# Will this change to a Trainium2 kernel pass its check?

The kernel runs 3 model parts in a row (internvit, dcn, santa) on the 8 cores of one Trainium2 chip. It is written with Tile and Bass and kept as a source tree under src/, which a build step joins into one file. The check builds it, runs it in the instruction-level simulator with the race detector on, and compares the outputs with a reference. The source before the change passes.

## The change

~~~diff
--- a/src/dcn/finish.py
+++ b/src/dcn/finish.py
@@ -49,10 +49,12 @@
         f.finish(t, p.y1, k.c.ident)
         f.finish(z, p.h2all, d.bn, d.bd3, k.stream.slot("d23"))
         keep(k, f, p, s.every1["A"], m)
-def run_rows(k, d, s, i, pair):
-    p = d.parts[i]
-    with k.flows.section("dcn_rows_" + p.name) as f:
-        if i == 1:
-            k.nc.scalar.preload_act_table_set(LOG_EXP)
-        f.finish(rows(k, f, d, p, [pair[:, b, :] for b in range(2)], s.every1[p.name]), pair, k.c.eps5)
+def run_others(k, d, s):
+    pp = k.arena.pp
+    with k.flows.section("dcn_rows") as f:
+        k.nc.scalar.preload_act_table_set(LOG_EXP)
+        c = rows(k, f, d, d.parts[2], [pp[3][:, 0, :]], s.every1["C"])
+        b = rows(k, f, d, d.parts[1], [pp[2][:, i, :] for i in range(2)], s.every1["B"])
+        f.finish(c, pp[3])
+        f.finish(b, pp[2], k.c.eps5)
 
--- a/src/internvit/enter.py
+++ b/src/internvit/enter.py
@@ -10,7 +10,6 @@
         k.stream.issue(f, "d1")
         turn, proj = Turn(k, f, v), Project(k, f, v)
         vbank = [pp[2][:, i, :].rearrange("p (b c) -> p b c", b=4) for i in range(2)]
-        proj.scale_weights()
         turn.block(2)
         turn.block(3)
         proj.lift()
@@ -61,7 +60,6 @@
         f.finish(proj.done[0, 1, 1], v.rsb)
         f.finish(proj.done["v", 1], v.rscol)
         f.finish(proj.const, v.head, v.tail, k.c.rest, k.c.turn)
-        f.finish(proj.scaled, v.gain, v.wraw)
         f.finish(turned, v.cols1, v.cols1b)
         f.finish(att.rowed, v.mneg, v.ws, v.pk1, k.c.ones, k.c.neg)
 
--- a/src/internvit/ln1.py
+++ b/src/internvit/ln1.py
@@ -18,11 +18,11 @@
     k.nc.scalar.preload_act_table_set(LOG_EXP)
     f.finish(k.late.load(f, f.act, k.sems.late), v.pk1)
     quarter(0)
-    k.spid = k.nc.sync.partition_id()
-    xl = f.load(f.sp, k.sems.own[0], v.xl[:], x[bass.ds(k.spid * P, P), :])
     weights = [f.load(f.sp, k.sems.w[b], v.wraw[:, b], ins[cfg.N + "w_" + n].rearrange("(p j) c -> p j c", p=P)) for b, n in enumerate("qkv")]
     for mark in weights:
         f.finish(mark, v.wraw)
+    k.spid = k.nc.sync.partition_id()
+    xl = f.load(f.sp, k.sems.own[0], v.xl[:], x[bass.ds(k.spid * P, P), :])
     for i in range(1, 4):
         quarter(i)
     pairs = x[0:384, :].rearrange("(n t) c -> t n c", t=2)
@@ -34,18 +34,23 @@
     with k.flows.section("vit_padding") as f:
         f.finish(f.dve.tick(k.nc.vector.memset(v.srall[:], 0.0)), v.srall)
         f.finish(f.dve.tick(k.nc.vector.memset(v.lift[:], 0.0)), v.lift)
-def statistics(k, v, between):
+def statistics(k, v, prepare):
     nc, c, pp = k.nc, k.c, k.arena.pp
     with k.flows.section("vit_statistics") as f:
         xl, e, weights = start_loads(k, f, v)
         fixed_parts(k, f, v)
         warm(k, pp[1][:, 0, :], 16)
+        turn = Turn(k, f, v)
+        f.pe.wait(v.loaded[0])
+        turn.block(0)
+        turn.block(1)
+        warm(k, pp[1][:, 0, :], 24)
         m = f.dve.tick(nc.vector.memset(v.bsel[:], 0.0))
         f.dve.wait(m, e)
         nc.vector.tensor_copy(v.gain[:], v.gb[:, 0, :])
-        m = f.dve.tick(nc.vector.tensor_copy(v.bsel[:, :, 3:6], v.gb[:, 1, :].unsqueeze(2).broadcast_to([P, cfg.KB, 3])))
-        f.finish(m, v.bsel, v.gain, v.gb, v.brow)
-        bsel = m
+        bsel = f.dve.tick(nc.vector.tensor_copy(v.bsel[:, :, 3:6], v.gb[:, 1, :].unsqueeze(2).broadcast_to([P, cfg.KB, 3])))
+        f.finish(bsel, v.bsel, v.gain, v.gb, v.brow)
+        prepare(f, bsel, *weights)
         f.dve.wait(statistics_of(k, f, v.st6, v.xl, 2, xl))
         m = aggregate(k, f, [v.mr[:, 0:2]], [v.st6[:]])
         f.act.wait(m)
@@ -58,12 +63,6 @@
         nc.vector.tensor_copy(v.t9[:, :, 2], v.mr[:])
         f.dve.wait(m)
         m = f.dve.tick(nc.vector.tensor_sub(v.t9[:, :, 1], v.mr[:], v.t9[:, :, 0]))
-        turn = Turn(k, f, v)
-        f.pe.wait(v.loaded[0])
-        turn.block(0)
-        turn.block(1)
-        warm(k, pp[1][:, 0, :], 24)
-        between(f, bsel, *weights)
         f.pe.wait(m)
         out = pp[2][0:ROWS, 0, 0:P]
         t = f.pe.tick(nc.tensor.matmul(out, v.t9[:].rearrange("p a b -> p (a b)"), c.ident[:], start=True, stop=True))
--- a/src/internvit/qkv.py
+++ b/src/internvit/qkv.py
@@ -1,16 +1,23 @@
 from src.internvit import config as cfg
 from src.internvit.ln1 import ROWS
 from src.common.pe import accumulate
-from src.common.types import ALU, P
+from src.common.types import ACT, ALU, P
 def lift_rows(k):
     return k.arena.pp[2][0:ROWS, 1, 0:384]
-def bias_rows(k, f, v, *ready):
+def prepare(k, f, v, bsel, *weights):
     nc, c, out = k.nc, k.c, lift_rows(k)
-    f.pe.wait(*ready)
+    f.pe.wait(bsel, *weights)
     for j in range(cfg.KB):
         nc.tensor.matmul(out, v.bsel[:, j, :], v.wraw[:, :, j, :], start=j == 0, stop=False)
     m = f.pe.tick(nc.tensor.matmul(out, c.pos[0:1, :], v.brow[0:1, :, :], start=False, stop=False))
     f.finish(m, v.wraw, v.bsel, v.brow, c.pos, k.arena.pp[2])
+    f.act.wait(bsel, *weights)
+    f.dve.wait(bsel, *weights)
+    for j in range(4):
+        a = nc.scalar.activation(v.ws[:, :, j, :], v.wraw[:, :, j, :], ACT.Identity, scale=v.gain[:, j : j + 1])
+        d = nc.vector.tensor_scalar(v.ws[:, :, 4 + j, :], v.wraw[:, :, 4 + j, :], v.gain[:, 4 + j : 5 + j], None, ALU.mult)
+    for m in (f.act.tick(a), f.dve.tick(d)):
+        f.finish(m, v.ws, v.wraw, v.gain)
 class Project:
     def __init__(self, k, f, v):
         self.k, self.f, self.v, self.done = k, f, v, {}
@@ -18,14 +25,8 @@
         self.halves = [rows[:, cfg.HALF * h : cfg.HALF * (h + 1)].rearrange("p (n t) -> p t n", t=2) for h in range(2)]
     def rows(self, half, b):
         return self.halves[half][:, b // 2, P * (b % 2) : P * (b % 2) + P]
-    def scale_weights(self):
-        f, v, nc = self.f, self.v, self.k.nc
-        for j in range(cfg.KB):
-            ins = nc.vector.tensor_scalar(v.ws[:, :, j, :], v.wraw[:, :, j, :], v.gain[:, j : j + 1], None, ALU.mult)
-        self.scaled = f.dve.tick(ins)
     def lift(self):
         f, v, nc, c, out = self.f, self.v, self.k.nc, self.k.c, lift_rows(self.k)
-        f.pe.wait(self.scaled)
         for j in range(cfg.KB):
             ins = nc.tensor.matmul(out, c.neg[:], v.ws[:, :, j, :], start=False, stop=j == cfg.KB - 1)
         m = f.pe.tick(ins)
@@ -48,7 +49,7 @@
     def heads(self, i, half, bank, xt, blocks=range(cfg.KB)):
         f, v, nc = self.f, self.v, self.k.nc
         s = slice(half * cfg.HALF, (half + 1) * cfg.HALF)
-        f.pe.wait(self.scaled, *xt)
+        f.pe.wait(*xt)
         for j in blocks:
             nc.tensor.matmul(bank, v.ws[:, i, j, :], v.xnT[:, j, s], start=j == 0, stop=False)
     def close(self, i, half, bank):
@@ -63,7 +64,7 @@
             self.done[i, half, h] = f.dve.tick(ins)
     def values(self, half, bank, xt, part):
         f, v, nc = self.f, self.v, self.k.nc
-        f.pe.wait(self.scaled, *xt, self.const)
+        f.pe.wait(*xt, self.const)
         for b in (2 * part, 2 * part + 1):
             p = half * 4 + b
             terms = [(v.xnT[:, j, p * P : (p + 1) * P], v.ws[:, 2, j, :]) for j in range(cfg.KB)]
--- a/src/santa/mlp.py
+++ b/src/santa/mlp.py
@@ -23,7 +23,7 @@
         f.pe.wait(c.summed)
         banks = [pp[i // 2][:, i % 2, :].rearrange("p (m q) -> p m q", m=2) for i in range(4)]
         hid = up(k, f, s, norm, banks, statistics, keep)
-        k.stream.issue(f, "sd3", norm.h[2])
+        k.stream.issue(f, "sd3", norm.h[6])
         blocks = s.yall[:].rearrange("p r m t -> p (r m) t")
         for i in range(2):
             m = f.dve.tick(nc.vector.tensor_copy(s.res[:, i : i + 1, :], blocks[:, bass.ds(k.pid + 8 * i, 1), :]))
--- a/src/schedule.py
+++ b/src/schedule.py
@@ -18,7 +18,7 @@
         internvit(k, line, v, m, d, s, att)
         tokens(k, line, m, d, s, dcn(k, line, m, d, s))
 def internvit(k, line, v, m, d, s, att):
-    ln1.statistics(k, v, lambda f, *ready: qkv.bias_rows(k, f, v, *ready))
+    ln1.statistics(k, v, lambda f, *ready: qkv.prepare(k, f, v, *ready))
     line.gather(v.srall[0 : ln1.ROWS], v.sr[0 : ln1.ROWS], "R p c -> S p R c")
     enter.run(k, v, att)
     enter.to_owners(line, v.mixa, v.gotA)
@@ -78,16 +78,15 @@
     vmlp.total_b(k, m)
     smlp.own_rows(k, s, m)
     line.to_first(own_rows(s, m, "B"))
-    finish.run_rows(k, d, s, 1, k.arena.pp[0])
-    line.to_first(rows(s, b))
-    for what in ("1A", "0A", "0B", "1B"):
+    for what in ("1A", "0A", "0B"):
         store(k, s, what)
     smlp.run_down(k, s)
     line.swap(s.got0, s.part0, "R p s t -> s p R t")
     line.swap(s.got1, s.part1, "R p s t -> s p R t")
-    finish.run_rows(k, d, s, 2, k.arena.pp[2])
-    line.to_first(rows(s, c))
-    store(k, s, "1C")
+    finish.run_others(k, d, s)
+    for p in (c, b):
+        line.to_first(rows(s, p))
+        store(k, s, "1" + p.name)
     for i in range(2):
         reduce(k, s, i)
         y2 = ((s.every2a[i], P, s.y2a[i]), (s.every2b[i], 64, s.y2b[i]))
~~~

## Review

The diff moves weight scaling into qkv.prepare and drops the waits on self.scaled in src/internvit/qkv.py. What do the first 80 lines of ln1.py show about which waits, banks and loads stand around the moved calls?

~~~text
$ cat -n src/internvit/ln1.py | sed -n '1,80p'
1	import concourse.bass as bass
2	from src.internvit import config as cfg
3	from src.common.norm import aggregate
4	from src.common.norm import statistics as statistics_of
5	from src.common.pe import warm
6	from src.common.types import ACT, LOG_EXP, P
7	ROWS = 9
8	DVE_COPIES = (3, 5)
9	def start_loads(k, f, v):
10	    ins, x, v.loaded = k.ins, k.ins[cfg.N + "x"], []
11	    def quarter(i):
12	        v.loaded.append(f.load(f.sp, k.sems.x[i], v.xs[i][:], x[256 * i : 256 * i + 256, :].rearrange("(p t) c -> p t c", t=2)))
13	        f.finish(v.loaded[i], v.xs[i])
14	    for i, n in enumerate(("g_a", "b_a")):
15	        f.load(f.act, k.sems.early, v.gb[:, i, :], ins[cfg.N + n].rearrange("(p j) -> p j", p=P))
16	    for b, n in enumerate("qkv"):
17	        e = f.load(f.act, k.sems.early, v.brow[0:1, b, :], ins[cfg.N + "b_" + n].rearrange("(o c) -> o c", o=1))
18	    k.nc.scalar.preload_act_table_set(LOG_EXP)
19	    f.finish(k.late.load(f, f.act, k.sems.late), v.pk1)
20	    quarter(0)
21	    k.spid = k.nc.sync.partition_id()
22	    xl = f.load(f.sp, k.sems.own[0], v.xl[:], x[bass.ds(k.spid * P, P), :])
23	    weights = [f.load(f.sp, k.sems.w[b], v.wraw[:, b], ins[cfg.N + "w_" + n].rearrange("(p j) c -> p j c", p=P)) for b, n in enumerate("qkv")]
24	    for mark in weights:
25	        f.finish(mark, v.wraw)
26	    for i in range(1, 4):
27	        quarter(i)
28	    pairs = x[0:384, :].rearrange("(n t) c -> t n c", t=2)
29	    for at, n, rows in ((0, 24, pairs[1]), (24, 24, pairs[0]), (48, 16, x[384:512, :]), (64, 64, x[512:1024, :])):
30	        own = f.load(f.sp, k.sems.own[1], v.xo[at : at + n, :], rows[bass.ds(k.spid * n, n), :])
31	    f.finish(own, v.xo)
32	    return xl, e, weights
33	def padding(k, v):
34	    with k.flows.section("vit_padding") as f:
35	        f.finish(f.dve.tick(k.nc.vector.memset(v.srall[:], 0.0)), v.srall)
36	        f.finish(f.dve.tick(k.nc.vector.memset(v.lift[:], 0.0)), v.lift)
37	def statistics(k, v, between):
38	    nc, c, pp = k.nc, k.c, k.arena.pp
39	    with k.flows.section("vit_statistics") as f:
40	        xl, e, weights = start_loads(k, f, v)
41	        fixed_parts(k, f, v)
42	        warm(k, pp[1][:, 0, :], 16)
43	        m = f.dve.tick(nc.vector.memset(v.bsel[:], 0.0))
44	        f.dve.wait(m, e)
45	        nc.vector.tensor_copy(v.gain[:], v.gb[:, 0, :])
46	        m = f.dve.tick(nc.vector.tensor_copy(v.bsel[:, :, 3:6], v.gb[:, 1, :].unsqueeze(2).broadcast_to([P, cfg.KB, 3])))
47	        f.finish(m, v.bsel, v.gain, v.gb, v.brow)
48	        bsel = m
49	        f.dve.wait(statistics_of(k, f, v.st6, v.xl, 2, xl))
50	        m = aggregate(k, f, [v.mr[:, 0:2]], [v.st6[:]])
51	        f.act.wait(m)
52	        m = f.act.tick(nc.scalar.activation(v.lnv[:], v.mr[:, 1:2], ACT.Ln, bias=c.eps6[:]))
53	        f.act.wait(m)
54	        nc.scalar.activation(v.mr[:, 1:2], v.lnv[:], ACT.Exp, scale=0.5)
55	        m = f.act.tick(nc.scalar.activation(v.mr[:, 2:3], v.lnv[:], ACT.Exp, scale=-0.5))
56	        f.dve.wait(m)
57	        m = f.dve.tick(nc.vector.tensor_copy(v.t9[:, :, 0], v.mr[:]))
58	        nc.vector.tensor_copy(v.t9[:, :, 2], v.mr[:])
59	        f.dve.wait(m)
60	        m = f.dve.tick(nc.vector.tensor_sub(v.t9[:, :, 1], v.mr[:], v.t9[:, :, 0]))
61	        turn = Turn(k, f, v)
62	        f.pe.wait(v.loaded[0])
63	        turn.block(0)
64	        turn.block(1)
65	        warm(k, pp[1][:, 0, :], 24)
66	        between(f, bsel, *weights)
67	        f.pe.wait(m)
68	        out = pp[2][0:ROWS, 0, 0:P]
69	        t = f.pe.tick(nc.tensor.matmul(out, v.t9[:].rearrange("p a b -> p (a b)"), c.ident[:], start=True, stop=True))
70	        f.dve.wait(t)
71	        m = f.dve.tick(nc.vector.tensor_copy(v.sr[0:ROWS, :], out))
72	        f.finish(m, v.sr, v.mr, v.t9, v.lnv, v.xl, v.st6, c.eps6, pp[2])
73	        f.finish(t, c.ident, c.ones, pp[1])
74	        for b, pair in ((0, pp[0]), (1, pp[3])):
75	            f.finish(turn.out[b], v.xnT, pair)
76	def fixed_parts(k, f, v):
77	    parts = ((v.va[:, 0, :, 64:128], 1.0, ()), (v.va[:, 1, :, 0:64], 1.0, (v.va,)), (v.mneg[:], 0.0, (v.mneg,)))
78	    parts += ((v.ka[64:128, :, :], 0.0, ()), (v.qa[64:128, :, :], 0.0, (v.qa,)), (v.ka[64:65, :, :], 1.0, (v.ka,)))
79	    for part, value, tensors in parts:
80	        m = f.pool.tick(k.nc.gpsimd.memset(part, value))
~~~

ln1.py 43-48 shows gain and bsel written on the vector engine, and line 66 passes bsel and the weight marks on. The diff deletes finish(proj.scaled, ...) in enter.py and adds f.finish in prepare. Where are finish, wait, tick and section defined, and who else touches ws, gain and wraw?

~~~text
$ grep -rnE 'def (finish|wait|tick|section|load|preload|issue)\b|\.(ws|gain|wraw|bsel)\b|"(ws|gain|wraw|bsel)"' src
src/internvit/norm2.py:43:    def finish(self):
src/internvit/plan.py:9:    "wraw": ([3, 8, 128], BF16, 38912),
src/internvit/plan.py:10:    "ws": ([3, 8, 128], BF16, 45056),
src/internvit/plan.py:25:    "bsel": ([8, 9], BF16, 72960),
src/internvit/plan.py:30:    "gain": ([8], F32, 74496),
src/internvit/enter.py:64:        f.finish(proj.scaled, v.gain, v.wraw)
src/internvit/enter.py:66:        f.finish(att.rowed, v.mneg, v.ws, v.pk1, k.c.ones, k.c.neg)
src/internvit/qkv.py:11:        nc.tensor.matmul(out, v.bsel[:, j, :], v.wraw[:, :, j, :], start=j == 0, stop=False)
src/internvit/qkv.py:13:    f.finish(m, v.wraw, v.bsel, v.brow, c.pos, k.arena.pp[2])
src/internvit/qkv.py:24:            ins = nc.vector.tensor_scalar(v.ws[:, :, j, :], v.wraw[:, :, j, :], v.gain[:, j : j + 1], None, ALU.mult)
src/internvit/qkv.py:30:            ins = nc.tensor.matmul(out, c.neg[:], v.ws[:, :, j, :], start=False, stop=j == cfg.KB - 1)
src/internvit/qkv.py:53:            nc.tensor.matmul(bank, v.ws[:, i, j, :], v.xnT[:, j, s], start=j == 0, stop=False)
src/internvit/qkv.py:69:            terms = [(v.xnT[:, j, p * P : (p + 1) * P], v.ws[:, 2, j, :]) for j in range(cfg.KB)]
src/internvit/ln1.py:23:    weights = [f.load(f.sp, k.sems.w[b], v.wraw[:, b], ins[cfg.N + "w_" + n].rearrange("(p j) c -> p j c", p=P)) for b, n in enumerate("qkv")]
src/internvit/ln1.py:25:        f.finish(mark, v.wraw)
src/internvit/ln1.py:43:        m = f.dve.tick(nc.vector.memset(v.bsel[:], 0.0))
src/internvit/ln1.py:45:        nc.vector.tensor_copy(v.gain[:], v.gb[:, 0, :])
src/internvit/ln1.py:46:        m = f.dve.tick(nc.vector.tensor_copy(v.bsel[:, :, 3:6], v.gb[:, 1, :].unsqueeze(2).broadcast_to([P, cfg.KB, 3])))
src/internvit/ln1.py:47:        f.finish(m, v.bsel, v.gain, v.gb, v.brow)
src/common/params.py:9:    def load(self, f, lane, sem):
src/common/flow.py:7:    def tick(self, ins):
src/common/flow.py:11:    def wait(self, *marks):
src/common/flow.py:21:    def load(self, lane, sem, out, in_):
src/common/flow.py:25:    def finish(self, mark, *tensors):
src/common/flow.py:38:    def section(self, name):
src/common/stream.py:19:    def issue(self, flow, upto, credit=None):
src/common/exchange.py:55:    def finish(self):
src/build.py:158:def load(name):
~~~

The grep gave the sites: tick, wait, load, finish and section lie in src/common/flow.py 7-38 and the tile sizes in src/internvit/plan.py. Following tick, wait and finish: are waits remembered across sections, and what does finish record for a later user of the same tensor?

~~~text
$ cat -n src/common/flow.py | sed -n '1,80p'
1	from contextlib import contextmanager
2	ENGINES = ("pe", "act", "dve", "pool", "sp")
3	SETS = 3
4	class Lane:
5	    def __init__(self, eng, sem, section):
6	        self.eng, self.sem, self.section, self.n, self.seen = eng, sem, section, 0, {}
7	    def tick(self, ins):
8	        ins.then_inc(self.sem, 1)
9	        self.n += 1
10	        return (self.sem, self.n, self.section)
11	    def wait(self, *marks):
12	        for mark in marks:
13	            if mark is not None and mark[2] == self.section and self.seen.get(id(mark[0]), 0) < mark[1]:
14	                self.seen[id(mark[0])] = mark[1]
15	                self.eng.wait_ge(mark[0], mark[1])
16	class Flow:
17	    def __init__(self, done, lanes, section):
18	        self.done, self.lanes, self.section, self.loads = done, lanes, section, {}
19	        for name, lane in lanes.items():
20	            setattr(self, name, lane)
21	    def load(self, lane, sem, out, in_):
22	        lane.eng.dma_start(out=out, in_=in_).then_inc(sem, 16)
23	        self.loads[sem] = self.loads.get(sem, 0) + 16
24	        return (sem, self.loads[sem], self.section)
25	    def finish(self, mark, *tensors):
26	        self.done.setdefault(mark[:2], []).extend(t[:] for t in tensors)
27	    def end(self, *tensors, lanes=ENGINES):
28	        for name in lanes:
29	            if self.lanes[name].n:
30	                self.finish((self.lanes[name].sem, self.lanes[name].n), *tensors)
31	class Flows:
32	    def __init__(self, tc):
33	        nc = tc.nc
34	        self.tc, self.count = tc, 0
35	        self.engines = dict(pe=nc.tensor, act=nc.scalar, dve=nc.vector, pool=nc.gpsimd, sp=nc.sync)
36	        self.sems = [{e: tc.alloc_semaphore(f"{e}{i}") for e in ENGINES} for i in range(SETS)]
37	    @contextmanager
38	    def section(self, name):
39	        sems = self.sems[self.count % SETS]
40	        self.count += 1
41	        done = {}
42	        flow = Flow(done, {e: Lane(self.engines[e], sems[e], self.count) for e in ENGINES}, self.count)
43	        with self.tc.tile_critical(name=name, done=done):
44	            yield flow
45	            for lane in flow.lanes.values():
46	                if lane.n:
47	                    done.setdefault((lane.sem, lane.n), [])
48	            for sem, n in flow.loads.items():
49	                done.setdefault((sem, n), [])
~~~

The grep placed ws at 45056 and gain at 74496 in src/internvit/plan.py. Which other tiles lie on the bytes of ws, which the diff now writes one section earlier?

~~~text
$ cat -n src/internvit/plan.py | sed -n '1,70p'
1	from src.common.types import BF16, F32
2	ENTER = {
3	    "xnT": ([8, 1024], BF16, 0),
4	    **{f"xs{i}": ([2, 1024], BF16, 16384 + 4096 * i) for i in range(4)},
5	    "rsb": ([2, 512], F32, 32768),
6	    "xl": ([1024], BF16, 36864),
7	    "pT": ([4, 512], BF16, 81920),
8	    "rc": ([512], F32, 86016),
9	    "wraw": ([3, 8, 128], BF16, 38912),
10	    "ws": ([3, 8, 128], BF16, 45056),
11	    "qa": ([2, 1024], BF16, 51200),
12	    "ka": ([2, 1024], BF16, 55296),
13	    "va": ([2, 8, 128], BF16, 59392),
14	    "srall": ([8, 128], BF16, 63488),
15	    "mixa": ([512], BF16, 63488),
16	    "mixb": ([512], BF16, 64512),
17	    "gotA": ([8, 64], BF16, 65536),
18	    "gotB": ([8, 64], BF16, 66560),
19	    "xo": ([1024], BF16, 67584),
20	    "xb": ([8, 128], F32, 69632),
21	    "lift": ([384], BF16, 69632),
22	    "head": ([384], BF16, 70400),
23	    "tail": ([384], F32, 71168),
24	    "sr": ([128], BF16, 72704),
25	    "bsel": ([8, 9], BF16, 72960),
26	    "rscol": ([8], F32, 73120),
27	    "lnv": ([1], F32, 73152),
28	    "t9": ([3, 3], BF16, 73184),
29	    "pk1": ([128], BF16, 73984),
30	    "gain": ([8], F32, 74496),
31	    "gb": ([2, 8], BF16, 74592),
32	    "cols1": ([64], F32, 74656),
33	    "cols1b": ([64], BF16, 74912),
34	    "brow": ([3, 128], BF16, 75168),
35	    "st6": ([2, 6], F32, 76000),
36	    "mr": ([3], F32, 76064),
37	    "mneg": ([2, 4, 72], BF16, 76512),
38	}
39	MLP = {
40	    "hA": ([2, 8, 64], BF16, 79872),
41	    "xhA": ([8, 64], BF16, 49152),
42	    "xhB": ([8, 64], BF16, 82944),
43	    "sqA": ([8, 64], BF16, 50176),
44	    "sqB": ([8, 64], BF16, 84992),
45	    "rsA": ([64], F32, 73728),
46	    "rsB": ([64], F32, 86272),
47	    "x2A": ([8, 64], F32, 40960),
48	    "cA": ([8, 64], F32, 43008),
49	    "x2B": ([8, 64], F32, 45056),
50	    "cB": ([8, 64], F32, 47104),
51	    "sA": ([8, 64], BF16, 49152),
52	    "sB": ([8, 64], BF16, 50176),
53	    "hid": ([16, 128], BF16, 51200),
54	    "y0AA": ([8, 24], BF16, 59392),
55	    "y0AB": ([8, 24], BF16, 59776),
56	    "y0AC": ([8, 16], BF16, 60160),
57	    "y0A": ([8, 64], BF16, 60416),
58	    "y0rA": ([512], BF16, 59392),
59	    "y0B": ([8, 64], BF16, 60416),
60	    "y0rB": ([512], BF16, 61440),
61	    "hB": ([2, 8, 64], BF16, 67584),
62	    "ob": ([8], F32, 77664),
63	    "db": ([8], F32, 77696),
64	    "gA": ([8, 64], BF16, 77824),
65	    "gB": ([8, 64], BF16, 78848),
66	}
~~~

flow.py 13 skips a mark of another section, so cross-section order rests on finish records; plan.py gives ws bytes 45056 to 51200 with no ENTER tile overlapping (x2B, cB, xhA, sqA, sA and sB lie there in MLP). The diff merges two dcn row sections. What do rows and the sections around it wait on in finish.py?

~~~text
$ cat -n src/dcn/finish.py | sed -n '1,60p'
1	from src.common.norm import aggregate, inverse_root
2	from src.common.pe import accumulate, blocks, turn
3	from src.common.types import ALU, BF16, LOG_EXP, P
4	def normalize(k, f, d, p):
5	    nc, r = k.nc, slice(0, p.rows)
6	    xp, mv, rs = p.xp[r], p.mv[r], p.rs[r]
7	    m = aggregate(k, f, [mv[:, b, :] for b in range(p.blocks)], [p.stall[r, :, b, :] for b in range(p.blocks)])
8	    root = inverse_root(k, f, rs, mv[:, :, 1], k.c.eps5[r], m)
9	    f.dve.wait(m)
10	    for b in range(p.blocks):
11	        ins = nc.vector.scalar_tensor_tensor(xp[:, b, :], xp[:, b, :], mv[:, b, 0:1], d.gn[r], ALU.subtract, ALU.mult)
12	    return f.dve.tick(ins), root
13	def deep(k, f, d, p, b, bank, ready, *free):
14	    w3, out, r = k.stream.view("d23", 1), bank[0 : p.rows, 0:256], slice(0, p.rows)
15	    f.pe.wait(*free)
16	    biases = [(k.c.ident[:, r], t[:]) for t in (d.bn, d.bd3)]
17	    z = f.pe.tick(accumulate(k, out, biases + [(p.h2all[:, j, p.block(b)], w3[:, j, :]) for j in range(8)]))
18	    f.dve.wait(z, *ready)
19	    return f.dve.tick(k.nc.vector.scalar_tensor_tensor(p.y1[r, b, :], p.xp[r, b, :], p.rs[r, b : b + 1], out, ALU.mult, ALU.add)), z
20	def keep(k, f, p, every, made):
21	    f.dve.wait(made)
22	    m = f.dve.tick(k.nc.vector.tensor_copy(every[0 : p.rows, 0], p.y1[0 : p.rows]))
23	    f.finish(m, every, p.y1)
24	def rows(k, f, d, p, banks, every):
25	    ready = normalize(k, f, d, p)
26	    for b in range(p.blocks):
27	        m, z = deep(k, f, d, p, b, banks[b], ready)
28	    f.finish(m, p.xp, p.stall, p.mv, p.rs, d.gn, p.y1)
29	    f.finish(z, p.h2all, d.bn, d.bd3, k.c.ident, k.stream.slot("d23"))
30	    keep(k, f, p, every, m)
31	    return m
32	def run_a(k, d, s):
33	    nc, pp, p = k.nc, k.arena.pp, d.parts[0]
34	    with k.flows.section("dcn_tokens") as f:
35	        bank = [pp[0][:, i, 0:P].bitcast(BF16).rearrange("p (m q) -> p m q", m=2) for i in range(2)]
36	        ready = normalize(k, f, d, p)
37	        made = [deep(k, f, d, p, b, pp[2][:, b, :], ready) for b in range(2)]
38	        for b, (m, z) in enumerate(made):
39	            f.pe.wait(m)
40	            t = f.pe.tick(turn(k, [bank[b][:, i, 0:96] for i in range(2)], blocks(p.y1[0:96, b, :], 2)))
41	            f.dve.wait(m)
42	            sm = f.dve.tick(nc.vector.bn_stats(d.st3[0:96, b, :], p.y1[0:96, b, :]))
43	            f.act.wait(t)
44	            ym = f.act.tick(nc.scalar.copy(d.y1T[:, :, p.block(b)], bank[b][:, :, 0:96]))
45	        f.finish(sm, d.st3)
46	        f.finish(ym, d.y1T, pp[0])
47	        f.finish(m, pp[2], p.xp, p.stall, p.mv, p.rs, d.gn, k.c.eps5)
48	        f.finish(sm, p.y1)
49	        f.finish(t, p.y1, k.c.ident)
50	        f.finish(z, p.h2all, d.bn, d.bd3, k.stream.slot("d23"))
51	        keep(k, f, p, s.every1["A"], m)
52	def run_rows(k, d, s, i, pair):
53	    p = d.parts[i]
54	    with k.flows.section("dcn_rows_" + p.name) as f:
55	        if i == 1:
56	            k.nc.scalar.preload_act_table_set(LOG_EXP)
57	        f.finish(rows(k, f, d, p, [pair[:, b, :] for b in range(2)], s.every1[p.name]), pair, k.c.eps5)
~~~

The diff changes the order of sections, swaps and stores in schedule.py. What stands before that hunk?

~~~text
$ cat -n src/schedule.py | sed -n '1,80p'
1	import concourse.bass as bass
2	from src.common.types import P
3	from src.dcn import cross0, cross1, finish, weights
4	from src.internvit import enter, half_b, ln1, qkv
5	from src.internvit import mlp as vmlp
6	from src.internvit.attend import Attend
7	from src.outputs import store
8	from src.santa import config as santa
9	from src.santa import mlp as smlp
10	from src.santa.down import reduce
11	from src.setup import arrivals, setup
12	def run(k):
13	    v, m, d, s = setup(k)
14	    pp, tiles = k.arena.pp, arrivals(v, m, d, s)
15	    att = Attend(k, v, (pp[0], pp[3]), [pp[2][:, i, :] for i in range(2)], [pp[1][:, i, :] for i in range(2)])
16	    ln1.padding(k, v)
17	    with k.x.line(len(tiles) + 1, [t[:] for t in tiles]) as line:
18	        internvit(k, line, v, m, d, s, att)
19	        tokens(k, line, m, d, s, dcn(k, line, m, d, s))
20	def internvit(k, line, v, m, d, s, att):
21	    ln1.statistics(k, v, lambda f, *ready: qkv.bias_rows(k, f, v, *ready))
22	    line.gather(v.srall[0 : ln1.ROWS], v.sr[0 : ln1.ROWS], "R p c -> S p R c")
23	    enter.run(k, v, att)
24	    enter.to_owners(line, v.mixa, v.gotA)
25	    half_b.run(k, v, m, att)
26	    enter.to_owners(line, v.mixb, v.gotB)
27	    line.to_sibling(m.hA[:, 1], m.hA[:, 0])
28	    vmlp.first(k, v, m, lambda f: weights.fold(k, f), lambda f: small_loads(k, f, d, s))
29	    line.to_sibling(m.hB[:, 1], m.hB[:, 0])
30	    line.to_sibling(m.gA[:], m.sA[:])
31	    vmlp.second_up(k, m)
32	    vmlp.total_a(k, m)
33	    for p in d.parts:
34	        line.gather(p.yT, getattr(m, "y0A" + p.name), "R p j q -> S p R j q")
35	    vmlp.used_up(k, d.flag)
36	    line.meet(d.flags, d.flag)
37	def dcn(k, line, m, d, s):
38	    a, b, c = d.parts
39	    x1 = lambda p: line.gather(p.x1all, p.x1h, "R p m c -> S p R m c")
40	    d2 = lambda p: line.swap(p.d2got, p.d2p, "R p s c -> s p R c")
41	    st = lambda p: line.gather(p.stall[0 : p.rows], p.st[0 : p.rows], "R p b c -> S p R b c")
42	    h2 = lambda p: line.gather(p.h2all, p.h2, "R p c -> S p R c")
43	    cross0.run(k, d)
44	    for send in (x1, d2):
45	        send(a)
46	    for p in (b, c):
47	        x1(p)
48	    cross1.run_a(k, d, m)
49	    for send in (h2, st):
50	        send(a)
51	    for p in (b, c):
52	        d2(p)
53	    finish.run_a(k, d, s)
54	    line.gather(s.st3all[0 : a.rows], d.st3[0 : a.rows], "R p b c -> S p R b c")
55	    line.gather(s.yall, d.y1T, "R p m t -> S p R m t")
56	    line.keep_count()
57	    others = cross1.others(k, d, m, s)
58	    line.to_first(rows(s, a), own_rows(s, m, "A"))
59	    line.to_sibling(m.gB[:], m.sB[:])
60	    h2(b)
61	    return others
62	def small_loads(k, f, d, s):
63	    b_down = k.ins[santa.N + "b_down"]
64	    own = [(s.bd[:, P * i : P * i + P], b_down[bass.ds(k.spid * P + 1024 * i, P)]) for i in range(2)]
65	    f.finish(weights.load_rows(k, f, d, *own), s.bd)
66	def rows(s, p):
67	    every = s.every1[p.name]
68	    return lambda r: every[0 : p.rows, r], p.y1[0 : p.rows], every
69	def own_rows(s, m, half):
70	    every = s.every0[half]
71	    return lambda r: every[:, r], getattr(m, "y0r" + half)[:], every
72	def tokens(k, line, m, d, s, others):
73	    a, b, c = d.parts
74	    smlp.run_up(k, s, *others)
75	    line.gather(c.h2all, c.h2, "R p c -> S p R c")
76	    for p in (b, c):
77	        line.gather(p.stall[0 : p.rows], p.st[0 : p.rows], "R p b c -> S p R b c")
78	    vmlp.total_b(k, m)
79	    smlp.own_rows(k, s, m)
80	    line.to_first(own_rows(s, m, "B"))
~~~

The diff replaces the credit norm.h[2] by norm.h[6] at the sd3 issue in mlp.py. Which engine ticks each entry of norm.h?

~~~text
$ cat -n src/santa/mlp.py | sed -n '1,80p'
1	import concourse.bass as bass
2	from src.dcn.rows import turn_own
3	from src.santa.down import down
4	from src.santa.up import Norm, spread, up
5	def run_up(k, s, b, c):
6	    pp, nc = k.arena.pp, k.nc
7	    with k.flows.section("santa_up") as f:
8	        def evacuate():
9	            b.within(f).evacuate()
10	            c.within(f).evacuate()
11	        def statistics():
12	            b.statistics()
13	            c.statistics()
14	        def keep():
15	            b.keep()
16	            c.keep()
17	        rows = spread(k, f, s, pp[2], evacuate)
18	        norm = Norm(k, f, s, rows, pp[2])
19	        c.total()
20	        c.hidden()
21	        b.turn()
22	        c.turn()
23	        f.pe.wait(c.summed)
24	        banks = [pp[i // 2][:, i % 2, :].rearrange("p (m q) -> p m q", m=2) for i in range(4)]
25	        hid = up(k, f, s, norm, banks, statistics, keep)
26	        k.stream.issue(f, "sd3", norm.h[2])
27	        blocks = s.yall[:].rearrange("p r m t -> p (r m) t")
28	        for i in range(2):
29	            m = f.dve.tick(nc.vector.tensor_copy(s.res[:, i : i + 1, :], blocks[:, bass.ds(k.pid + 8 * i, 1), :]))
30	        f.finish(m, s.res, s.yall)
31	        f.finish(c.kept, pp[3])
32	        f.finish(norm.last, pp[2], s.mv, s.st3all)
33	        f.finish(norm.h[15], s.tt, s.rs, k.c.eps5)
34	        f.finish(hid[-1], pp[0], pp[1], s.hid, k.tail.cols)
35	        f.end(s.h, k.c.identf, k.c.ident, *(k.stream.slot(f"su{j}") for j in range(4)), lanes=("pe",))
36	def own_rows(k, s, vm):
37	    with k.flows.section("vit_rows") as f:
38	        f.finish(turn_own(k, f, vm.y0B, vm.y0rB, s.every0["B"], k.arena.pp[2][:, 0, :]), k.arena.pp[2])
39	def run_down(k, s):
40	    pp = k.arena.pp
41	    with k.flows.section("santa_down") as f:
42	        banks = [pp[2 + i // 2][:, i % 2, :] for i in range(4)]
43	        z, last = down(k, f, s, banks)
44	        for m in last:
45	            f.finish(m, pp[2], pp[3])
46	        f.finish(z, s.hid, *(k.stream.slot(f"sd{j}") for j in range(4)))
~~~

The first grep placed issue at src/common/stream.py 19. Does issue wait on the credit on the loading queue, and what would a later credit hold up behind it?

~~~text
$ cat -n src/common/stream.py | sed -n '1,70p'
1	class Stream:
2	    def __init__(self, tc, arena):
3	        self.arena = arena
4	        self.sems = [tc.alloc_semaphore(f"slot_{i}") for i in range(len(arena.ring))]
5	        self.keys, self.loads, self.slots, self.marks = [], {}, {}, {}
6	        self.next = 0
7	    def plan(self, loads, slots):
8	        for (key, parts), slot in zip(loads, slots, strict=True):
9	            self.keys.append(key)
10	            self.loads[key], self.slots[key] = parts, slot
11	    def slot(self, key):
12	        return self.arena.ring[self.slots[key]]
13	    def view(self, key, part=0):
14	        at = 0
15	        for i, (_, (a, b)) in enumerate(self.loads[key]):
16	            if i == part:
17	                return self.slot(key)[:, at : at + a * b].rearrange("p (a b) -> p a b", a=a)
18	            at += a * b
19	    def issue(self, flow, upto, credit=None):
20	        flow.sp.wait(credit)
21	        last = self.keys.index(upto)
22	        while self.next <= last:
23	            key = self.keys[self.next]
24	            for part, (src, _) in enumerate(self.loads[key]):
25	                self.marks[key] = flow.load(flow.sp, self.sems[self.slots[key]], self.view(key, part), src)
26	            flow.finish(self.marks[key], self.slot(key))
27	            self.next += 1
28	    def ready(self, lane, key):
29	        lane.wait(self.marks[key])
~~~

The diff puts C and B on separate banks and lets B read its tiles after run_down; finish.py rows shows finish records for y1, h2all, d23; stream.py makes sp wait on the credit; mlp.py did not show the norm.h engines. Open: B bytes overlapped by down tiles, the h marks, arrivals order. Where are these placed and set?

~~~text
$ grep -rnE '"(xp|stall|h2all|mv|rs|gn|bn|bd3|y1|part[01]|got[01]|hid|res|every)[^"]*"|self\.h\b|norm\.h\b|"(sd3|d23)"|def (arrivals|line|to_first|swap|meet|keep_count)' src
src/internvit/norm2.py:10:        for n in ("x2", "c", "xh", "sq", "rs", "h", "s"):
src/internvit/norm2.py:48:        self.h = f.dve.tick(nc.vector.tensor_add(self.th[:, 0], self.c[:], self.wide("b_m")))
src/internvit/norm2.py:49:        f.finish(self.h, self.th)
src/internvit/feed.py:7:        self.h = getattr(m, "h" + half)
src/internvit/feed.py:14:            ins = accumulate(k, self.banks[g][:, i, :], ((w[j // 4][:, j % 4, c : c + P], self.h[:, :, j, :]) for j in range(cfg.KB)))
src/internvit/half_b.py:25:        k.stream.issue(f, "d23", xt)
src/internvit/plan.py:5:    "rsb": ([2, 512], F32, 32768),
src/internvit/plan.py:26:    "rscol": ([8], F32, 73120),
src/internvit/plan.py:45:    "rsA": ([64], F32, 73728),
src/internvit/plan.py:46:    "rsB": ([64], F32, 86272),
src/internvit/plan.py:53:    "hid": ([16, 128], BF16, 51200),
src/dcn/parts.py:1:NAMES = ("yT", "own", "x1", "x1h", "h1", "d2p", "x1all", "d2got", "x2", "xp", "st", "stall", "mv", "rs", "h2", "h2all", "y1")
src/dcn/config.py:7:    return out + [("d23", [(rows("w_d2"), (2, 1024)), (rows("w_d3"), (8, 256))])]
src/dcn/cross0.py:40:    nc, pp, w, out = k.nc, k.arena.pp, k.stream.view("d23", 0), []
src/dcn/cross0.py:75:        f.finish(shared, k.stream.slot("d23"), k.c.ident)
src/dcn/plan.py:12:    "gn": ([256], BF16, 69632),
src/dcn/plan.py:13:    "bn": ([256], BF16, 70144),
src/dcn/plan.py:14:    "bd3": ([256], BF16, 70656),
src/dcn/plan.py:18:    **parts("stall", lambda n, b: [8, b, 6], F32, 76512, 76896, 73152),
src/dcn/plan.py:21:    **parts("mv", lambda n, b: [b, 2], F32, 77504, 77536, 77632),
src/dcn/plan.py:22:    **parts("rs", lambda n, b: [b], F32, 77568, 77600, 77792),
src/dcn/plan.py:24:    **parts("h2all", lambda n, b: [8, 8 * n], BF16, 79872, 82944, 86016),
src/dcn/plan.py:33:    "xpA": ([2, 256], F32, 4096),
src/dcn/plan.py:34:    "xpB": ([2, 256], F32, 6144),
src/dcn/plan.py:37:    **parts("y1", lambda n, b: [b, 256], BF16, 40960, 41984, 43008),
src/dcn/plan.py:39:    "xpC": ([1, 256], F32, 63488),
src/dcn/plan.py:40:    "y1T": ([2, 192], BF16, 49152),
src/dcn/finish.py:14:    w3, out, r = k.stream.view("d23", 1), bank[0 : p.rows, 0:256], slice(0, p.rows)
src/dcn/finish.py:29:    f.finish(z, p.h2all, d.bn, d.bd3, k.c.ident, k.stream.slot("d23"))
src/dcn/finish.py:50:        f.finish(z, p.h2all, d.bn, d.bd3, k.stream.slot("d23"))
src/dcn/cross1.py:70:        f.finish(shared, k.stream.slot("d23"), k.c.ident)
src/common/consts.py:13:    "rest": ([1], F32, 1440),
src/common/exchange.py:13:    def keep_count(self):
src/common/exchange.py:28:    def meet(self, flags, flag):
src/common/exchange.py:30:    def swap(self, out, mine, pattern):
src/common/exchange.py:41:    def to_first(self, *items):
src/common/exchange.py:62:    def line(self, n, outs):
src/setup.py:25:    for n in ("y2a", "y2b", "every2a", "every2b"):
src/setup.py:28:    s.every0, s.every1 = ({p: getattr(s, n + p) for p in parts} for n, parts in (("every0", "AB"), ("every1", "ABC")))
src/setup.py:33:def arrivals(v, m, d, s):
(61 lines in all)
~~~

src/dcn/plan.py places h2allB at 82944, stallB at 76896, mvB at 77536, rsB at 77600, xpB at 6144, y1B at 41984, gn, bn and bd3 from 69632. The norm.h setter was not shown. Which santa tiles lie on those bytes, which slots are named, and what fills the h list?

~~~text
$ grep -rnE '(BF16|F32), [0-9(]|\bh\b.*(tick|append|=)|\.h\[|tick\(|\.wait\(|section\(|sd[0-9{]|su[0-9{]' src/santa
src/santa/down.py:5:    w = [k.stream.view(f"sd{j}") for j in range(4)]
src/santa/down.py:9:        f.pe.wait(free.get(n - 4))
src/santa/down.py:10:        z = f.pe.tick(accumulate(k, bank, ((w[j // 2][:, j % 2, m * P : (m + 1) * P], s.hid[:, j, :]) for j in range(8))))
src/santa/down.py:13:        lane.wait(z)
src/santa/down.py:14:        free[n] = lane.tick(copy(part[:, core, :], bank))
src/santa/down.py:20:    with k.flows.section(f"santa_reduce{i}") as f:
src/santa/down.py:22:            f.finish(f.pe.tick(warm(k, pp[2][:, 0, :], 24)), pp[2], k.c.ones)
src/santa/down.py:26:            z = f.pe.tick(accumulate(k, o, ((x, k.c.ident[:]) for x in shares)))
src/santa/down.py:27:            f.dve.wait(z)
src/santa/down.py:28:            m = f.dve.tick(nc.vector.tensor_add(y2[:n], o, s.bd[:n, i * P : (i + 1) * P]))
src/santa/down.py:32:            m = f.dve.tick(nc.vector.tensor_add(every[:n, 0, :], o, s.bd[:n, i * P : (i + 1) * P]))
src/santa/config.py:7:    out = [(f"su{j}", [(rows("w_up")[:, 4 * j : 4 * j + 4, :], (4, 1024))]) for j in range(4)]
src/santa/config.py:8:    return out + [(f"sd{j}", [(rows("w_down")[:, 2 * j : 2 * j + 2, :], (2, 2048))]) for j in range(4)]
src/santa/mlp.py:7:    with k.flows.section("santa_up") as f:
src/santa/mlp.py:23:        f.pe.wait(c.summed)
src/santa/mlp.py:26:        k.stream.issue(f, "sd3", norm.h[2])
src/santa/mlp.py:29:            m = f.dve.tick(nc.vector.tensor_copy(s.res[:, i : i + 1, :], blocks[:, bass.ds(k.pid + 8 * i, 1), :]))
src/santa/mlp.py:33:        f.finish(norm.h[15], s.tt, s.rs, k.c.eps5)
src/santa/mlp.py:35:        f.end(s.h, k.c.identf, k.c.ident, *(k.stream.slot(f"su{j}") for j in range(4)), lanes=("pe",))
src/santa/mlp.py:37:    with k.flows.section("vit_rows") as f:
src/santa/mlp.py:41:    with k.flows.section("santa_down") as f:
src/santa/mlp.py:46:        f.finish(z, s.hid, *(k.stream.slot(f"sd{j}") for j in range(4)))
src/santa/plan.py:3:    "part0": ([8, 192], BF16, 51200),
src/santa/plan.py:4:    "part1": ([8, 192], BF16, 54272),
src/santa/plan.py:5:    "y2a0": ([128], BF16, 57344),
src/santa/plan.py:6:    "y2a1": ([128], BF16, 57600),
src/santa/plan.py:7:    "y2b0": ([128], BF16, 57856),
src/santa/plan.py:8:    "y2b1": ([128], BF16, 58112),
src/santa/plan.py:9:    "bd": ([256], BF16, 72640),
src/santa/plan.py:11:OVER_Y = {"every0A": ([8, 512], BF16, 0)}
src/santa/plan.py:13:    "yall": ([8, 2, 192], BF16, 0),
src/santa/plan.py:14:    "every1B": ([8, 2, 256], BF16, 6144),
src/santa/plan.py:15:    "st3all": ([8, 2, 6], F32, 16384),
src/santa/plan.py:16:    "mv": ([2, 2], F32, 16768),
src/santa/plan.py:17:    "rs": ([2], F32, 16800),
src/santa/plan.py:18:    "every1C": ([8, 1, 256], BF16, 16896),
src/santa/plan.py:19:    "tt": ([4, 192], F32, 24576),
src/santa/plan.py:20:    "hid": ([8, 192], BF16, 27648),
src/santa/plan.py:21:    "res": ([2, 192], BF16, 30720),
src/santa/plan.py:24:    6: {"got0": ([8, 192], BF16, 0), "got1": ([8, 192], BF16, 3072)},
(59 lines in all)
~~~

An earlier search pointed to exchange.py 13-62 for keep_count, swap, to_first and line. The diff moves to_first of B behind two swaps and behind C. Do these calls rely on a fixed order of arrivals or on a semaphore count that the new order changes?

~~~text
$ cat -n src/common/exchange.py | sed -n '1,80p'
1	from collections import Counter
2	from contextlib import contextmanager
3	from concourse import mybir
4	from concourse.replica_groups import get_cc_xor_peer_info, get_hbm_peer
5	from src.common.types import CORES, GROUPS
6	class Line:
7	    def __init__(self, tc, cc):
8	        self.tc, self.cc, self.used, self.sent, self.sources = tc, cc, 0, None, []
9	        self.broadcasts, self.single = 0, Counter()
10	    def _sem(self):
11	        self.used += 1
12	        return self.cc.sems[self.used - 1]
13	    def keep_count(self):
14	        self.sent = self._sem()
15	    def _broadcast(self, out, mine, **pattern):
16	        sem = self._sem()
17	        if self.sent:
18	            self.broadcasts += self.tc.nc.gpsimd.remote_dma_broadcast_local_sem_inc
19	            self.sources.append(mine)
20	        return sem, self.cc.remote_dma_broadcast_einops(out, mine, remote_sem=sem, local_sem=self.sent, **pattern)
21	    def _single(self, arm, to, out, mine, sem):
22	        if self.sent:
23	            self.single[arm] += bin(to["dma_engine_mask"]).count("1")
24	        self.cc.remote_dma(out, mine, remote_sem=sem, local_sem=self.sent, **to)
25	    def gather(self, out, mine, pattern, **wait):
26	        sem, inc = self._broadcast(out[:], mine[:], repeat=pattern)
27	        self.cc.wait_inc(sem, inc, acquire=[out[:]], **wait)
28	    def meet(self, flags, flag):
29	        self.gather(flags, flag, "R p c -> S p R c", block_collective=True)
30	    def swap(self, out, mine, pattern):
31	        sem, inc = self._broadcast(out[:], mine[:], rearrange=pattern)
32	        self.cc.wait_inc(sem, inc, acquire=[out[:]])
33	    def to_sibling(self, out, mine):
34	        sem = self._sem()
35	        self.sources += [mine] if self.sent else []
36	        for arm in self.tc.SwitchCoreId([mybir.EngineType.Pool], n=128):
37	            peer = get_hbm_peer(arm.pa)
38	            to = dict(pid=peer.peer_pid, routing_id=peer.peer_routing_id, dma_engine_mask=peer.peer_dma_mask)
39	            self._single(arm.logical, to, out, mine, sem)
40	        self.cc.wait_inc(sem, 16, acquire=[out])
41	    def to_first(self, *items):
42	        sem = self._sem()
43	        self.sources += [mine for _, mine, _ in items] if self.sent else []
44	        route = lambda core, rank, node: get_cc_xor_peer_info(core, rank, node_id_4=node)
45	        total = sum(bin(route(r, r, 0).peer_dma_mask).count("1") for r in range(1, CORES))
46	        for arm in self.tc.SwitchCoreId([mybir.EngineType.Pool], n=128):
47	            rank = arm.logical % CORES
48	            if rank:
49	                peer = route(arm.logical, rank, arm.node_id_4)
50	                to = dict(pid=peer.peer_pid, routing_id=peer.peer_routing_id, dma_engine_mask=peer.peer_dma_mask)
51	                for slot, mine, _ in items:
52	                    self._single(arm.logical, to, slot(rank), mine, sem)
53	            else:
54	                self.cc.wait_inc(sem, total * len(items), acquire=[every[:] for _, _, every in items])
55	    def finish(self):
56	        for arm in self.tc.SwitchCoreId([mybir.EngineType.Pool], n=128):
57	            self.cc.wait_inc(self.sent, self.broadcasts + self.single[arm.logical], acquire_for_writing=self.sources, block_collective=True)
58	class Exchange:
59	    def __init__(self, k):
60	        self.k = k
61	    @contextmanager
62	    def line(self, n, outs):
63	        with self.k.tc.collective(replica_groups=GROUPS, sems=n, shared_outs=outs) as cc:
64	            yield Line(self.k.tc, cc)
~~~

exchange.py answered: each call takes its own arrival semaphore and waits its own total, so reordering mixes no arrival counts; down.py reduce feeds later sends. Open: every2 tiles that peers may send while core 0 reads B tiles or stores every1B, the ring placement of got0, and what fills norm.h. Where are these set?

~~~text
$ grep -rnE 'every2|^    [0-9]+: \{|OVER_Y|self\.h( |,|\.|\[)|class Norm|h\.append|\bring\b.*[=(]|stream\.(issue|plan|ready)|^(SLOTS|RING|BASE)|"xpB"|"every1B"' src
src/outputs.py:23:        for every, a, n in ((s.every2a[i], 0, P), (s.every2b[i], P, 64)):
src/internvit/norm2.py:48:        self.h = f.dve.tick(nc.vector.tensor_add(self.th[:, 0], self.c[:], self.wide("b_m")))
src/internvit/norm2.py:49:        f.finish(self.h, self.th)
src/internvit/feed.py:7:        self.h = getattr(m, "h" + half)
src/internvit/feed.py:14:            ins = accumulate(k, self.banks[g][:, i, :], ((w[j // 4][:, j % 4, c : c + P], self.h[:, :, j, :]) for j in range(cfg.KB)))
src/internvit/mlp.py:28:        k.stream.issue(f, "sd0", b.h)
src/internvit/mlp.py:39:        k.stream.issue(f, "sd1", share_a(k, f, m, pp[2], done, b.carried))
src/internvit/half_b.py:25:        k.stream.issue(f, "d23", xt)
src/internvit/half_b.py:30:        k.stream.issue(f, "su3", f.pe.tick(warm(k, pp[3][:, 0, :], 96)))
src/internvit/enter.py:10:        k.stream.issue(f, "d1")
src/internvit/attend.py:4:RING = 4
src/schedule.py:93:        y2 = ((s.every2a[i], P, s.y2a[i]), (s.every2b[i], 64, s.y2b[i]))
src/dcn/plan.py:34:    "xpB": ([2, 256], F32, 6144),
src/dcn/weights.py:7:        k.stream.ready(f.dve, key)
src/common/arena.py:4:SLOTS, SLOT_BYTES = 15, 8192
src/common/arena.py:7:RING_AT = 0
src/common/arena.py:20:        self.ring = [self._at(f"ring{i}", [SLOT_BYTES // 2], BF16, RING_AT + i * SLOT_BYTES) for i in range(SLOTS)]
src/common/arena.py:21:        self.ring += [self._at(f"ring{SLOTS + i}", [SLOT_BYTES // 2], BF16, WORK_AT + LATE_AT + i * SLOT_BYTES) for i in range(LATE_SLOTS)]
src/setup.py:11:SLOTS = [*range(19), 0, 1, 9]
src/setup.py:17:    k.stream.plan(vit.loads(ins) + dcn.loads(ins) + santa.loads(ins), SLOTS)
src/setup.py:21:    more += [(s, place("santa2", splan.OVER_Y)), (s, over("santa3", splan.OVER_UP, 2, 4))]
src/setup.py:25:    for n in ("y2a", "y2b", "every2a", "every2b"):
src/setup.py:35:    return [v.srall, v.gotA, v.gotB, *(getattr(m, n + h) for n in "hg" for h in "AB"), d.flags, *parts, s.st3all, s.yall, *s.every0.values(), *s.every1.values(), s.got0, s.got1, *s.every2a, *s.every2b]
src/santa/down.py:23:        for b, (n, y2, every) in enumerate(((128, s.y2a[i], s.every2a[i]), (64, s.y2b[i], s.every2b[i]))):
src/santa/mlp.py:26:        k.stream.issue(f, "sd3", norm.h[2])
src/santa/plan.py:11:OVER_Y = {"every0A": ([8, 512], BF16, 0)}
src/santa/plan.py:14:    "every1B": ([8, 2, 256], BF16, 6144),
src/santa/plan.py:24:    6: {"got0": ([8, 192], BF16, 0), "got1": ([8, 192], BF16, 3072)},
src/santa/plan.py:25:    7: {"every0B": ([8, 512], BF16, 0)},
src/santa/plan.py:26:    8: {"h": ([16, 192], BF16, 0)},
src/santa/plan.py:27:    11: {"every1A": ([8, 2, 256], BF16, 0)},
src/santa/plan.py:28:    12: {f"every2{h}{i}": ([8, 128], BF16, 2048 * (2 * "ab".index(h) + i)) for h in "ab" for i in range(2)},
src/santa/up.py:16:class Norm:
src/santa/up.py:18:        self.k, self.f, self.s, self.spread, self.rows, self.h = k, f, s, spread, rows, {}
src/santa/up.py:22:        f.dve.wait(self.spread, self.h.get(j - 4))
src/santa/up.py:27:        self.h[j] = f.act.tick(nc.scalar.activation(s.h[:, j, :], t, ACT.Identity, bias=k.tail.col(cfg.N + "b_m", j), scale=k.tail.col(cfg.N + "g_m", j)))
~~~

The grep showed norm.h filled by act ticks (src/santa/up.py 27), got0 and got1 in slot 6, every2 in slot 12, sd3 last in SLOTS at ring slot 9; it did not show to which ring slots xpB and every1B belong, so that stays partly open. Does the check on the changed kernel bear out a pass?

## Verdict

1. The change scales ws in vit_statistics on act and dve, drops waits on proj.scaled, moves the B rows behind run_down, and raises the sd3 credit.
2. Before, proj.scaled ordered ws inside the enter section. Now prepare waits on bsel and the weight marks on pe, act and dve; bsel follows the gain copy (ln1.py 45-46). The ticks of the last scaling on each engine are finish records on ws, which Tile likely awaits before the next section. In ENTER no tile overlaps ws bytes 45056 to 51200 (plan.py 3-37).
3. Weight loads keep their own semaphores; xl is only issued later on sp. The partition id still precedes xl and xo. No cycle was seen.
4. The merged section uses pp[3] for C and pp[2] for B. santa_down records its last marks on both (mlp.py 44-45); C and B share no bank.
5. exchange.py takes a fresh arrival semaphore for each call, so the new order mixes no arrival counts.
6. B reads now follow the swaps. got0 and got1 lie in slot 6, every2 slot 12; stallB, h2allB and y1B lie in work tiles. The base of xpB against every1B was not read and stays open, but peers sent B without awaiting core 0's B rows before too.
7. norm.h[j] is ticked on act (up.py 27) and dve waits on h[j-4] (up.py 22), so h[6] likely comes without sd3. The weightiest risk, the ws handover, likely holds.

Forecast: passes.

## The check

~~~text
tile_stack_internvit_dcn_santa.py: 37 modules, 1672 lines
Relative error of output 0 in the simulator: 2.665e-03
Relative error of output 1 in the simulator: 4.486e-03
Relative error of output 2 in the simulator: 5.110e-03
1 passed
~~~

## What the pass rests on

The check passed with errors of 2.665e-03, 4.486e-03 and 5.110e-03, so it did not show what the safety rests on. The diff to qkv.py makes act scale wraw blocks 0 to 3, and the act wait in prepare names the weight marks. Does act lose its order after the weight loads without those marks?

The f.act.wait(bsel, *weights) in prepare makes act wait for the three weight loads that sp issues into v.wraw (src/internvit/ln1.py) before it scales blocks 0 to 3 into v.ws. The patch keeps the bsel mark, which covers v.gain, and takes only the weight marks. The waits of pe and dve on the same marks do not bind act. Act should then read v.wraw while the loads are in flight or not yet landed, so the check should report unwritten bytes or a data race on v.wraw.

~~~diff
--- a/src/internvit/qkv.py
+++ b/src/internvit/qkv.py
@@ -11,7 +11,7 @@
         nc.tensor.matmul(out, v.bsel[:, j, :], v.wraw[:, :, j, :], start=j == 0, stop=False)
     m = f.pe.tick(nc.tensor.matmul(out, c.pos[0:1, :], v.brow[0:1, :, :], start=False, stop=False))
     f.finish(m, v.wraw, v.bsel, v.brow, c.pos, k.arena.pp[2])
-    f.act.wait(bsel, *weights)
+    f.act.wait(bsel)
     f.dve.wait(bsel, *weights)
     for j in range(4):
         a = nc.scalar.activation(v.ws[:, :, j, :], v.wraw[:, :, j, :], ACT.Identity, scale=v.gain[:, j : j + 1])
~~~

The build should succeed and the run should fail on v.wraw at the act activation in prepare: likely an uninitialized read, otherwise a RaceCondition between that read and a weight load.

~~~text
tile_stack_internvit_dcn_santa.py: 37 modules, 1672 lines
E   concourse.bass_interp.WorkerRaceCondition: Worker process crashed during simulation: 1 (exit code 1), 2 (exit code 1), 3 (exit code 1), 4 (exit code 1), 5 (exit code 1), 6 (exit code 1), 7 (exit code 1), 8 (exit code 1)
E   Worker 1 raised bass_rust.RaceCondition: Single-core race (core 0)
E   READ(timed_kernel/vit_wraw_158) without proper synchronization with prior op WRITE(timed_kernel/vit_wraw_158) that updates w0 to 16, but this READ only waited on w0 >= 0. The prior op is SDMA packets on HWDGE queue of SP (qSPDynamicHW) engines 0,1,2,3,4,5,6,7,8,9,10,11,12,13,14,15 (#1 on engine 0).
E   Prior Instruction I-325 :  SP DMACopy out=[dt.bfloat16@timed_kernel/vit_wraw_158_set:[[3072, 128], [1, 1024]]] in=[dt.bfloat16@internvit_w_q_set:[[1024, 128], [1, 1024]]] queue=qSPDynamicHW mode=Copy oob_is_err=True cce_op=AluOpType.bypass single_packet=False ant_dge_precooked=True  update:S[w0]+=16 layer=timed_kernel
E   Current Instruction I-434 : ACT Activation wait:S[dve2]>=2 out=[dt.bfloat16@timed_kernel/vit_ws_159_set:[[3072, 128], [1024, 3], [1, 128]]] in=[dt.bfloat16@timed_kernel/vit_wraw_158_set:[[3072, 128], [1024, 3], [1, 128]], 0, dt.float32@timed_kernel/vit_gain_179_set:[[8, 128], [1, 1]], 0] func=ActivationFunctionType.Identity  layer=timed_kernel
E   Prior WRITE AP: PhysicalAccessPattern(ap=[[3072, 128], [1, 1024]], offset=0, dtype=dt.bfloat16, dynamic_ap_info=None, memref='timed_kernel/vit_wraw_158', memsetref='timed_kernel/vit_wraw_158_set', shape_register=None, bass_ap=None)
E   Current READ AP: PhysicalAccessPattern(ap=[[3072, 128], [1024, 3], [1, 128]], offset=0, dtype=dt.bfloat16, dynamic_ap_info=None, memref='timed_kernel/vit_wraw_158', memsetref='timed_kernel/vit_wraw_158_set', shape_register=None, bass_ap=None)
E   Shadow view of prior WRITE:10
E   Shadow view of current READ:113
E   Prior Instruction Traceback:
E     File "test_sim_stack_internvit_dcn_santa.py", line 1161, in test_tile_stack_internvit_dcn_santa
E       _rtest()
E     File "test_sim_stack_internvit_dcn_santa.py", line 867, in test_tile_stack_internvit_dcn_santa
E       _ret = tile_stack_internvit_dcn_santa_kernel(tc, ins, outs)
E     File "src/main.py:23, in tile_stack_internvit_dcn_santa_kernel
E       schedule__run(k)
E     File "src/schedule.py:18, in schedule__run
E       schedule__internvit(k, line, v, m, d, s, att)
E     File "src/schedule.py:21, in schedule__internvit
E       internvit_ln1__statistics(k, v, lambda f, *ready: internvit_qkv__prepare(k, f, v, *ready))
E     File "src/internvit/ln1.py:40, in internvit_ln1__statistics
E       xl, e, weights = internvit_ln1__start_loads(k, f, v)
E     File "src/internvit/ln1.py:21, in internvit_ln1__start_loads
E       weights = [f.load(f.sp, k.sems.w[b], v.wraw[:, b], ins[internvit_config__N + "w_" + n].rearrange("(p j) c -> p j c", p=common_types__P)) for b, n in enumerate("qkv")]
E     File "src/common/flow.py:22, in load
E       lane.eng.dma_start(out=out, in_=in_).then_inc(sem, 16)
E   Current Instruction Traceback:
E     File "test_sim_stack_internvit_dcn_santa.py", line 1161, in test_tile_stack_internvit_dcn_santa
E       _rtest()
E     File "test_sim_stack_internvit_dcn_santa.py", line 867, in test_tile_stack_internvit_dcn_santa
E       _ret = tile_stack_internvit_dcn_santa_kernel(tc, ins, outs)
E     File "src/main.py:23, in tile_stack_internvit_dcn_santa_kernel
E       schedule__run(k)
E     File "src/schedule.py:18, in schedule__run
E       schedule__internvit(k, line, v, m, d, s, att)
E     File "src/schedule.py:21, in schedule__internvit
E       internvit_ln1__statistics(k, v, lambda f, *ready: internvit_qkv__prepare(k, f, v, *ready))
E     File "src/internvit/ln1.py:53, in internvit_ln1__statistics
E       prepare(f, bsel, *weights)
E     File "src/schedule.py:21, in <lambda>
...
E     File "src/internvit/qkv.py:17, in internvit_qkv__prepare
E       a = nc.scalar.activation(v.ws[:, :, j, :], v.wraw[:, :, j, :], common_types__ACT.Identity, scale=v.gain[:, j : j + 1])
E   caused by RuntimeError: in instruction I-434: OpDebugInfo(OpDebugInfoData { op_name: None, tensorizer_id: None, filename: Some("tile_stack_internvit_dcn_santa.py"), lineno: Some(1284), bass_funcname: Some("internvit_qkv__prepare"), kernel_name: Some("test_tile_stack_internvit_dcn_santa:timed_kernel"), 
E   (The other workers' errors are in this exception's `raised`, and on stderr.)
1 failed
~~~

## Why

In src/internvit/qkv.py, prepare lets act scale blocks 0 to 3 of v.wraw into v.ws, and the SP queue loads v.wraw. The changed kernel passed with act waiting on bsel and the three weight marks. With only the weight marks taken from that wait, worker 1 reported a RaceCondition: the act read had waited on w0 >= 0, while the w_q load raises w0 to 16. That pair of runs isolates act's wait on the weight loads; the handover of v.ws to the next section, the sd3 credit and the moved B rows were not isolated.

In the passing run, reads of v.wraw held where the reading engine was itself ordered after the loads; in the failing run, act's read failed where only pe and dve kept their waits on the weight marks.

Read before the verdict: src/internvit/ln1.py:1-80, src/common/flow.py:1-80, src/internvit/plan.py:1-70, src/dcn/finish.py:1-60, src/schedule.py:1-80, src/santa/mlp.py:1-80, src/common/stream.py:1-70, src/common/exchange.py:1-80.
